# Will this change to a Trainium2 kernel pass its check?

The kernel runs 4 model parts in a row (falcon, t5enc, olmo, t5dec) on the 8 cores of one Trainium2 chip. It is written with Tile and Bass and kept as a source tree under src/, which a build step joins into one file. The check builds it, runs it in the instruction-level simulator with the race detector on, and compares the outputs with a reference. The source before the change passes.

## The change

~~~diff
--- a/src/olmo/ffn.py
+++ b/src/olmo/ffn.py
@@ -47,7 +47,7 @@
     s.products(ps[:], pairs, first=ks[0] == 0, last=ks[-1] == FT - 1)
 def down_copy(s, ps, i, n, c=0):
     w = ps.shape[1]
-    evacuate(s, "dve" if (n + c) % 2 and i == 0 else "act", s.part[i][n][:, c * w : (c + 1) * w], ps[:])
+    evacuate(s, "dve" if (n + c) % 2 else "act", s.part[i][n][:, c * w : (c + 1) * w], ps[:])
 def down_late_last(s, i, ns, banks):
     ps = {n: s.bank(b, [P, 512], F32, "dn") for n, b in zip(ns, banks)}
     for ks in (range(0, 4), range(4, 6), range(6, FT)):
--- a/src/t5dec/self_attention.py
+++ b/src/t5dec/self_attention.py
@@ -19,12 +19,13 @@
 def x_transposed(st):
     banks = [st.bank(4 + part, [P, 8, T], BF, f"hps{part}") for part in range(2)]
     transpose_gained(st, banks, st.tile("hT", [P, KD, T]), st.x, st.g_a)
-def x_scales(st, ssq, bank):
+def x_scales(st, ssq):
     rs, scale = (st.tile(name, [P, 1], F32) for name in ("rs1", "scale1"))
     inv_sqrt_on_act(st, rs[:], ssq[:], 1.0 / D, EPS)
     st.nc.vector.tensor_scalar(out=scale[:], in0=rs[:], scalar1=0.125, scalar2=None, op0=ALU.mult)
+def x_scale_rows(st, bank):
     ps = st.bank(bank, [P, T], name="rsb1_ps")
-    column_to_rows(st, ps[:], [rs[:]], st.consts.identf[:], st.tile("rsb1", [P, T], F32)[:])
+    column_to_rows(st, ps[:], [st.rs1[:]], st.consts.identf[:], st.tile("rsb1", [P, T], F32)[:])
 def own_x_columns(st):
     cols, ps = st.xs[:].rearrange("t (q m) -> t m q", m=2), st.bank(5, [P, 2, T], BF, "xsps")
     st.transpose(ps, st.tile("xsT", [P, 2, T]), [cols[:, m, :] for m in range(2)])
@@ -96,8 +97,9 @@
 def self_attention(st, warm_k, warm_s, warm_v):
     ssq = x_squares(st)
     x_transposed(st)
+    x_scales(st, ssq)
     self_qk(st, "qsT", "wq", 2)
-    x_scales(st, ssq, 5)
+    x_scale_rows(st, 5)
     self_qk(st, "ksT", "wk", 3, scaled=True)
     st.keep_warm(warm_k, bank=0)
     prob, sums = self_softmax(st, self_scores(st))
~~~

## Review

The change moves x_scales ahead of self_qk for "wq", splits off x_scale_rows with bank 5, and drops the i == 0 condition in down_copy. What does src/t5dec/self_attention.py show about banks, tiles and order around these calls?

~~~text
$ cat -n src/t5dec/self_attention.py | sed -n '1,80p'
1	from src.common.arena import flat
2	from src.common.exchange import gather_slots
3	from src.common.hw import ALU, BF, CW, D, F32, KD, P, half_rows
4	from src.common.norms import column_to_rows, inv_sqrt_on_act, square_sums
5	from src.common.products import evacuate, onto_tokens, times_rows, transpose_gained
6	from src.common.softmax import exponents, negated_row_max, open_with_mask
7	from src.t5dec.config import EPS, HL, T
8	def gains(st, name, shape, pattern, bank):
9	    n = shape[1]
10	    ps = st.bank(bank, shape, name=f"{name}_ps")
11	    cols = st.t[f"{name}_row"][:].rearrange(pattern, k=n)
12	    for k in range(n):
13	        st.products(ps[:, k : k + 1], [(cols[:, k, :], st.consts.ones[0:1, 0:1])], first=k == 0, last=k == n - 1)
14	    evacuate(st, "dve", st.tile(name, shape, F32)[:], ps[:])
15	def x_squares(st):
16	    ssq = st.tile("ssq1", [P, 1], F32)
17	    square_sums(st, ssq[:], st.x, flat(st.v))
18	    return ssq
19	def x_transposed(st):
20	    banks = [st.bank(4 + part, [P, 8, T], BF, f"hps{part}") for part in range(2)]
21	    transpose_gained(st, banks, st.tile("hT", [P, KD, T]), st.x, st.g_a)
22	def x_scales(st, ssq, bank):
23	    rs, scale = (st.tile(name, [P, 1], F32) for name in ("rs1", "scale1"))
24	    inv_sqrt_on_act(st, rs[:], ssq[:], 1.0 / D, EPS)
25	    st.nc.vector.tensor_scalar(out=scale[:], in0=rs[:], scalar1=0.125, scalar2=None, op0=ALU.mult)
26	    ps = st.bank(bank, [P, T], name="rsb1_ps")
27	    column_to_rows(st, ps[:], [rs[:]], st.consts.identf[:], st.tile("rsb1", [P, T], F32)[:])
28	def own_x_columns(st):
29	    cols, ps = st.xs[:].rearrange("t (q m) -> t m q", m=2), st.bank(5, [P, 2, T], BF, "xsps")
30	    st.transpose(ps, st.tile("xsT", [P, 2, T]), [cols[:, m, :] for m in range(2)])
31	def self_qk(st, name, w, bank, scaled=False):
32	    ps, w = st.bank(bank, [P, 2, T], name=f"{name}ps"), st.t[w]
33	    st.project(ps, w, st.hT)
34	    out = st.tile(name, [P, 2, T])
35	    if scaled:
36	        times_rows(st, out[:], ps[:], st.rsb1[:])
37	    else:
38	        evacuate(st, "act", out[:], ps[:])
39	def self_v(st, bank, between):
40	    ps = st.bank(bank, [P, CW], name="vsps")
41	    st.products(ps[:], onto_tokens(st.hT, st.wv, range(0, KD // 2)), last=False)
42	    result = between()
43	    st.products(ps[:], onto_tokens(st.hT, st.wv, range(KD // 2, KD)), first=False)
44	    evacuate(st, "act", st.tile("vs", [P, CW])[:], ps[:], gain=st.rs1[:])
45	    return result
46	def weight_by_head(st, sums, bank):
47	    nc = st.nc
48	    rinv, rb = st.tile("ss_rinv", [P, HL], F32), st.tile("ss_rb", [P, HL, 32], F32)
49	    nc.vector.reciprocal(rinv[:], sums[:])
50	    nc.vector.tensor_copy(out=rb[:], in_=rinv[:].unsqueeze(2).broadcast_to([P, HL, 32]))
51	    ps = st.bank(bank, [P, T], name="ss_rps")
52	    nc.tensor.transpose(ps[:], rb[:].rearrange("t h i -> t (h i)"), st.consts.identf[:])
53	    rq = st.tile("ss_rq", [P, T], F32)
54	    evacuate(st, "act", rq[:], ps[:])
55	    return rq
56	def self_scores(st):
57	    scores = [st.bank(2 + par, [P, 2, P], name=f"ss{par}") for par in range(2)]
58	    for par in range(2):
59	        open_with_mask(st, scores[par][:], heads=2)
60	    for pair in range(2):
61	        for par in range(2):
62	            rows = half_rows(par)
63	            qk = [(st.qsT[rows, pair, :], st.ksT[rows, pair, :])]
64	            st.products(scores[par][:, pair, :], qk, first=False, last=pair == 1)
65	    return scores
66	def self_softmax(st, scores):
67	    nm, bias, sums = (st.tile(name, [P, HL], F32) for name in ("ss_nm", "ss_bias", "ss_sum"))
68	    prob, scale = st.tile("ss_p", [P, HL, P]), st.scale1[:]
69	    for par in range(2):
70	        of_par = lambda t: t[:].rearrange("p (pair par) -> p par pair", par=2)[:, par, :]
71	        negated_row_max(st, of_par(nm), scores[par][:])
72	        evacuate(st, "dve", of_par(bias), of_par(nm), gain=scale)
73	        for pair in range(2):
74	            h = 2 * pair + par
75	            one = slice(h, h + 1)
76	            exponents(st, prob[:, h, :], scores[par][:, pair, :], scale=scale, bias=bias[:, one], sums=sums[:, one])
77	    return prob, sums
78	def self_probT(st, prob, sums):
79	    rq = weight_by_head(st, sums, 4)
80	    pps = st.bank(5, [P, HL, T], BF, "ss_pps")
~~~

Lines 22 to 27 hold x_scales with bank 5 for rsb1_ps, and line 20 puts hps1 in bank 5. The other half of the change is in src/olmo/ffn.py: down_copy at line 50 writes s.part[i][n] on act for i == 1, and the change lets dve take odd n + c. Who calls down, down_late_last and down_copy, and what reads part?

~~~text
$ grep -rnE 'down\(|down_late_last|down_copy|\.part\b|"part|down_sum' src
src/schedule.py:28:    with falcon.exchange_down():
src/schedule.py:29:        x = falcon.down()
src/t5dec/layer.py:47:        loads = [load for n in range(4) for load in gate_up(self, n)] + down(self, DOWN_AHEAD)
src/t5dec/layer.py:52:        self.stream(down(self, DOWN_BEHIND), behind=copied, desc=FREE, name="t5dec_down")
src/t5dec/plan.py:40:def down(st, parts):
src/olmo/layer.py:12:from src.olmo.ffn import down, down_late_last, finish_hidden, gate_up, gate_up_open
src/olmo/layer.py:143:            self.ex.broadcast("yown", self.y_own[i][:], self.ys[i][:], settle="part", **TO_OWNERS)
src/olmo/layer.py:148:        self.part = [self.tiles([f"part{i}_{n}" for n in range(4)], [P, 512]) for i in range(NT)]
src/olmo/layer.py:149:        down_late_last(self, 0, (0, 1, 2), (0, 1, 2))
src/olmo/layer.py:152:                down(self, 0, n, (n,))
src/olmo/layer.py:153:            send_partials(self, 0, n, "part0")
src/olmo/layer.py:155:        self.ex.arrive("part0", [self.part_all0])
src/olmo/layer.py:156:        down(self, 1, 0, (5,))
src/olmo/layer.py:157:        send_partials(self, 1, 0, "part1")
src/olmo/layer.py:159:        down(self, 1, 1, (6,))
src/olmo/layer.py:160:        send_partials(self, 1, 1, "part1")
src/olmo/layer.py:161:        down(self, 1, 2, (7, 2))
src/olmo/layer.py:162:        send_partials(self, 1, 2, "part1")
src/olmo/layer.py:163:        self.ex.arrive("part1", self.part_all1[:3])
src/olmo/layer.py:165:            down(self, 1, 3, (5, 3), part)
src/olmo/layer.py:166:            send_partials(self, 1, 3, "part13", slice(part * CW, (part + 1) * CW))
src/olmo/layer.py:167:        self.ex.arrive("part13", self.part_all1[3:])
src/olmo/layer.py:177:        self.ex.settle("part")
src/olmo/final.py:7:    part = s.part[i][n][:, cols]
src/olmo/final.py:9:        s.ex.broadcast(name, s.part_all1[n][:, cols], part, settle="part", rearrange="R (S t) f -> S (R t) f")
src/olmo/final.py:13:        s.ex.broadcast(name, s.part_all0[b::8, :, :], block, settle="part", rearrange="R (S t) c -> S t R c")
src/olmo/plan.py:12:    **{f"part{i}_{n}": 188 + 4 * i + n for i in range(NT) for n in range(4)},
src/olmo/plan.py:24:BEHIND = {"y0": "ssq", "part0": "mix0", "part1": "mix1", "x": "ssq"}
src/olmo/attention.py:58:    s.ex.gather(f"mix{i}", flat(s.mix_all[i], keep=2), flat(mt), settle="part", **COLUMNS)
src/olmo/ffn.py:38:def down(s, i, n, banks, part=None):
src/olmo/ffn.py:42:        down_sum(s, ps, i, n * 512 + c * w, range(FT))
src/olmo/ffn.py:43:        down_copy(s, ps, i, n, c)
src/olmo/ffn.py:44:def down_sum(s, ps, i, lo, ks):
src/olmo/ffn.py:48:def down_copy(s, ps, i, n, c=0):
src/olmo/ffn.py:50:    evacuate(s, "dve" if (n + c) % 2 and i == 0 else "act", s.part[i][n][:, c * w : (c + 1) * w], ps[:])
src/olmo/ffn.py:51:def down_late_last(s, i, ns, banks):
src/olmo/ffn.py:55:            down_sum(s, ps[n], i, n * 512, ks)
src/olmo/ffn.py:57:                down_copy(s, ps[n], i, n)
src/olmo/qkv.py:54:    send_sums(s, "ssq", ps, s.tile("statT", [4, P], F32), s.ssq_all, settle="part")
src/olmo/oproj.py:21:    s.ex.gather(f"y{i}", s.y_all[i][:], ys[:], settle="part", **COLUMNS)
(55 lines in all)
~~~

The calls for i == 1 lie in src/olmo/layer.py lines 156 to 166, and part lives in 188 + 4*i + n of src/olmo/plan.py. What stands around these calls: bank numbers and other work on dve?

~~~text
$ cat -n src/olmo/layer.py | sed -n '90,169p'
90	        row_max(self, 0, 1)
91	        exponents(self, 0, 0)
92	        exponents(self, 0, 1)
93	        row_max(self, 1, 0)
94	        project(self, self.vps[1], "w_v", 1, range(5, 11))
95	        self.keep_warm(1, 1)
96	        normalize(self, 0, 0)
97	        normalize(self, 0, 1)
98	        exponents(self, 1, 0)
99	        row_max(self, 1, 1)
100	        exponents(self, 1, 1)
101	        probs_T(self, 0, (4, 1))
102	        mix_heads(self, 0, (2, 3))
103	        project(self, self.vps[1], "w_v", 1, range(11, KD))
104	        evacuate(self, "act", self.v[1][:], self.vps[1][:])
105	        self.tile("x2T", [P, KD, T])
106	        self.keep_warm(1, 0)
107	        normalize(self, 1, 0)
108	        normalize(self, 1, 1)
109	        probs_T(self, 1, (4, 5))
110	        mix_heads(self, 1, (6, 7))
111	        make_late_matrices(self)
112	    def output_projection(self, fill):
113	        x_part(self, 0, (0, 1, 2, 3))
114	        fill(1, 6)
115	        fill(2, 7)
116	        o_project(self, 0, (4, 5))
117	        o_project(self, 1, (4, 5))
118	        x_part(self, 1, (6, 7))
119	        fill(3, 5)
120	        x_part(self, 1, (4,), first=2)
121	        fill(4, 5)
122	        loads = [*self.gate_up[GATE_UP_EARLY:], *down_loads(self)]
123	        self.stream(loads, behind=self.ex.arrived["y0"], in_flight=IN_FLIGHT, name="olmo_down")
124	        keep_warm_in(self, self.x2ps[1, 0][:], 3)
125	    def hidden(self, store_late, load_next):
126	        y_norm(self, 0)
127	        y_parts(self, 0)
128	        x_part(self, 1, (5,), first=3)
129	        store_late()
130	        early, late = range(0, 4), range(4, 8)
131	        gate_up_open(self, early)
132	        gate_up(self, early, range(0, 2), slice(0, P))
133	        y_norm(self, 1)
134	        y_parts(self, 1)
135	        gate_up(self, early, range(0, 2), slice(P, T))
136	        gate_up_open(self, late)
137	        gate_up(self, late, range(0, 2))
138	        gate_up(self, range(0, 8), range(2, 14))
139	        load_next()
140	        self.nc.scalar.preload_act_table_set("silu_and_others")
141	        finish_hidden(self, range(14, KD))
142	        for i in range(NT):
143	            self.ex.broadcast("yown", self.y_own[i][:], self.ys[i][:], settle="part", **TO_OWNERS)
144	        self.ex.arrive("yown", self.y_own, hold=True)
145	    def down_product(self, load_more):
146	        self.nc.scalar.preload_act_table_set("natural_log_exp_and_others")
147	        self.tile("late", [P, 4, CW], F32)
148	        self.part = [self.tiles([f"part{i}_{n}" for n in range(4)], [P, 512]) for i in range(NT)]
149	        down_late_last(self, 0, (0, 1, 2), (0, 1, 2))
150	        for n in range(4):
151	            if n == 3:
152	                down(self, 0, n, (n,))
153	            send_partials(self, 0, n, "part0")
154	        load_more(self.ex.last_send)
155	        self.ex.arrive("part0", [self.part_all0])
156	        down(self, 1, 0, (5,))
157	        send_partials(self, 1, 0, "part1")
158	        own_rows(self, 4)
159	        down(self, 1, 1, (6,))
160	        send_partials(self, 1, 1, "part1")
161	        down(self, 1, 2, (7, 2))
162	        send_partials(self, 1, 2, "part1")
163	        self.ex.arrive("part1", self.part_all1[:3])
164	        for part in range(2):
165	            down(self, 1, 3, (5, 3), part)
166	            send_partials(self, 1, 3, "part13", slice(part * CW, (part + 1) * CW))
167	        self.ex.arrive("part13", self.part_all1[3:])
168	    def final_rows(self, begin_next, load_more):
169	        begin_next(0)
~~~

Lines 156 to 166 show copies for i == 1 with own_rows after the arrival of "part0" between them, so the copies of n = 1, of n = 2 with c = 1 and of n = 3 part 0 change engine. What do send_partials and own_rows do in src/olmo/final.py?

~~~text
$ cat -n src/olmo/final.py | sed -n '1,80p'
1	from src.common.arena import view
2	from src.common.hw import CW, D, ENG, F32, N_CORES, P
3	from src.common.norms import inv_sqrt_on_act, square_sums
4	from src.common.products import scaled_plus, times
5	from src.olmo.config import EPS, NT, TOK, YC, YW
6	def send_partials(s, i, n, name, cols=slice(0, 512)):
7	    part = s.part[i][n][:, cols]
8	    if i:
9	        s.ex.broadcast(name, s.part_all1[n][:, cols], part, settle="part", rearrange="R (S t) f -> S (R t) f")
10	        return
11	    for b in (2 * n, 2 * n + 1):
12	        block = part[:, (b - 2 * n) * CW : (b - 2 * n + 1) * CW]
13	        s.ex.broadcast(name, s.part_all0[b::8, :, :], block, settle="part", rearrange="R (S t) c -> S t R c")
14	def add_partials(s, ps):
15	    s.products(ps[:], ((s.consts.ident[:], s.part_all0[:, r, :]) for r in range(N_CORES)))
16	def fold_partials(s, ps):
17	    blocks = lambda b: s.part_all1[b // 2][:, b % 2 * CW : (b % 2 + 1) * CW]
18	    s.products(ps[:], ((s.fold[:, 8 - b : 8 - b + P], blocks(b)) for b in range(8)))
19	def own_rows(s, bank):
20	    ps, ss = s.bank(bank, [P, NT], F32, "oss"), s.tile("oss", [P, NT], F32)
21	    for i in range(NT):
22	        pairs = ((s.blk[:], s.y_own[i][:, c : c + 1]) for c in range(YC, YW))
23	        s.products(ps[:, i : i + 1], pairs, first=i == 0, last=i == NT - 1)
24	    inv_sqrt_on_act(s, ss[:], ps[:], 1.0 / D, EPS)
25	    for i in range(NT):
26	        scaled_plus(s, s.late[:, i, :], view(s.y_own[i], 0, [CW]), ss[:, i : i + 1], s.xown[:, i, :])
27	def square_rows(s, y, i):
28	    st = s.fs[i] = s.tile(f"fs{i}", [P, 2], F32)
29	    square_sums(s, st[:, 0:1], y, s.tile("junk", [P, CW])[:])
30	    times(s, s.late[:, 2 + i, :], y, s.gm[:])
31	def norm_and_add(s, i, bank, out):
32	    st, tot = s.fs[i], s.bank(bank, [P, 1], F32, "ft")
33	    s.products(tot[:], [(s.blk[:], st[:, 0:1])])
34	    inv_sqrt_on_act(s, st[:, 1:2], tot[:], 1.0 / D, EPS)
35	    scaled_plus(s, out, s.late[:, 2 + i, :], st[:, 1:2], s.late[:, i, :])
36	def rows_to_rank0(s):
37	    def store(lo, hi):
38	        at = P + lo * TOK
39	        dst = s.out[at : at + (hi - lo) * TOK, :].rearrange("(r t) (b c) -> (t b) r c", t=TOK, b=8)
40	        s.nc.sync.dma_start(dst, s.rows1[:, lo:hi, :])
41	    pieces, cuts = [(slice(0, CW), s.rows1[:, 0, :])], ((0, 1), (1, 4), (4, 8))
42	    s.ex.to_rank0("rows", s.rows1, pieces, cuts, store=store, engines=(ENG.Pool, ENG.SP))
~~~

The first part of src/t5dec/self_attention.py imports evacuate, used by down_copy as well, from src/common/products.py. What does that file show of evacuate on act and on dve?

~~~text
$ cat -n src/common/products.py | sed -n '1,80p'
1	from src.common.hw import ACTF, ALU, KD, P
2	def accumulate(layer, out, pairs, *, first=True, last=True, each=None, **how):
3	    pairs = list(pairs)
4	    assert pairs
5	    for n, (lhsT, rhs) in enumerate(pairs):
6	        start, stop = first and n == 0, last and n == len(pairs) - 1
7	        inst = layer.nc.tensor.matmul(out, lhsT=lhsT, rhs=rhs, start=start, stop=stop, **how)
8	        if each:
9	            each(inst)
10	    return inst
11	def onto_columns(w, x, m, ks=range(KD)):
12	    return ((w[:, k, m * P : (m + 1) * P], x[:, k, :]) for k in ks)
13	def onto_every(w, x, n, j, ks=range(KD)):
14	    w = w[:].rearrange("p k (q n) -> p k n q", n=n)
15	    return ((w[:, k, j, :], x[:, k, :]) for k in ks)
16	def onto_tokens(x, w, ks=range(KD)):
17	    return ((x[:, k, :], w[:, k, :]) for k in ks)
18	def keep_warm(layer, bank, n):
19	    ident = layer.consts.ident[:]
20	    for _ in range(n):
21	        layer.nc.tensor.matmul(bank, ident, ident.unsqueeze(1).to_broadcast([P, 4, P]), start=True, stop=True)
22	def keep_warm_in(layer, bank, n):
23	    rhs = layer.consts.ident[:].unsqueeze(1).to_broadcast([P, 4, P])
24	    for _ in range(n):
25	        layer.nc.tensor.matmul(bank, layer.consts.zeros, rhs, start=False, stop=False, skip_group_check=True)
26	def transpose_blocks(layer, out, blocks, ident=None):
27	    for n, block in enumerate(blocks):
28	        layer.nc.tensor.transpose(out[:, n, :], block, layer.consts.ident[:] if ident is None else ident)
29	def transpose_out(layer, ps, out, blocks, split=(("dve", 0),), ident=None):
30	    transpose_blocks(layer, ps, blocks, ident)
31	    ends = [at for _, at in split[1:]] + [ps.shape[1]]
32	    for (engine, lo), hi in zip(split, ends):
33	        if lo < hi:
34	            evacuate(layer, engine, out[:, lo:hi, :], ps[:, lo:hi, :])
35	def turn_blocks(layer, out, blocks, *, first=True, last=True):
36	    for n, block in enumerate(blocks):
37	        start = first and n == 0
38	        layer.nc.tensor.matmul(
39	            out[:, n, :], block, layer.consts.ident[:], start=start, stop=last, skip_group_check=True
40	        )
41	def evacuate(layer, engine, out, src, gain=None, bias=None):
42	    act, dve = layer.nc.scalar, layer.nc.vector
43	    if engine == "act":
44	        if bias is not None:
45	            return act.activation(out, src, ACTF.Identity, bias=bias, scale=1.0 if gain is None else gain)
46	        if gain is not None:
47	            return act.activation(out, src, ACTF.Copy, scale=gain)
48	        return act.copy(out, src)
49	    if gain is None and bias is None:
50	        return dve.tensor_copy(out, src)
51	    if gain is None:
52	        return dve.tensor_scalar(out, src, bias, None, ALU.add)
53	    if bias is None:
54	        return dve.tensor_scalar(out, src, gain, None, ALU.mult)
55	    return dve.tensor_scalar(out, src, gain, bias, ALU.mult, ALU.add)
56	def plus(layer, out, a, b):
57	    return layer.nc.vector.tensor_tensor(out=out, in0=a, in1=b, op=ALU.add)
58	def times(layer, out, a, b):
59	    return layer.nc.vector.tensor_tensor(out=out, in0=a, in1=b, op=ALU.mult)
60	def scaled_plus(layer, out, x, scale, y):
61	    layer.nc.vector.scalar_tensor_tensor(out=out, in0=x, scalar=scale, in1=y, op0=ALU.mult, op1=ALU.add)
62	def gelu(layer, out, x, bias=0.0):
63	    return layer.nc.scalar.activation(out=out, in_=x, func=ACTF.Gelu_apprx_tanh, bias=bias)
64	def times_rows(layer, out, ps, rows):
65	    return times(layer, out, ps, rows.unsqueeze(1).broadcast_to(list(out.shape)))
66	def gain_blocks(layer, out, src, gains):
67	    times(layer, out, src, gains.unsqueeze(2).broadcast_to(list(out.shape)))
68	def transpose_gained(layer, banks, out, x, gains, columns=None, acts=0):
69	    slots = x.rearrange("t (d k) -> t k d", k=KD)
70	    for half, ps in enumerate(banks):
71	        transpose_blocks(layer, ps, [slots[:, 8 * half + n, :] for n in range(8)])
72	    gain_blocks(layer, out[:, 0:8, :], banks[0], gains[:, 0:8])
73	    for n in range(acts):
74	        evacuate(layer, "act", out[:, 8 + n, :], banks[1][:, n, :], gain=columns[:, 8 + n : 9 + n])
75	    gain_blocks(layer, out[:, 8 + acts :, :], banks[1][:, acts:, :], gains[:, 8 + acts :])
~~~

evacuate differs by engine at lines 41 to 55; send_partials calls ex.broadcast with settle "part", and own_rows puts scaled_plus on nc.vector. How does src/common/exchange.py route a broadcast?

~~~text
$ cat -n src/common/exchange.py | sed -n '1,80p'
1	from contextlib import contextmanager
2	from concourse import bass
3	from src.common.arena import flat
4	from src.common.hw import ENG, N_CORES, WHOLE_CHIP
5	from src.common.routes import arms, engines_to, mask_of
6	COLUMNS = dict(repeat="R p f -> S p R f")
7	ROWS = dict(repeat="R p f -> S (R p) f")
8	SPREAD = dict(repeat="R (i j) f -> S (R i) (j f)", sizes={"i": 16, "j": 8})
9	TO_OWNERS = dict(rearrange="R (S t) c -> S (t R) c")
10	class Group:
11	    def __init__(self, slot):
12	        self.slot, self.due, self.sources = slot, [0] * N_CORES, [[] for _ in range(N_CORES)]
13	class Exchange:
14	    def __init__(self, tc, cc, number):
15	        self.tc, self.nc, self.cc, self.number = tc, tc.nc, cc, number
16	        self._free, self._slots, self._groups, self._due = iter(cc.sems), {}, {}, {}
17	        self.arrived = {}
18	    def slot(self, name):
19	        if name not in self._slots:
20	            self._slots[name] = next(self._free)
21	        return self._slots[name]
22	    def share(self, name, other):
23	        self._slots[name] = self._slots[other]
24	    def _owe(self, name, counts):
25	        due = self._due.setdefault(name, [0] * N_CORES)
26	        for rank, count in counts:
27	            due[rank] += count
28	    def _group(self, name):
29	        if name not in self._groups:
30	            self._groups[name] = Group(self.slot(("settle", name)))
31	        return self._groups[name]
32	    def _key(self, name):
33	        return f"sent{self.number}" + ("" if name is None else f".{name}")
34	    def covered(self, inst, name=None):
35	        reason = "the arrivals cover this core's own block"
36	        self.tc.declare_no_dep(inst.ins, group=self._key(name), reason=reason)
37	        return inst
38	    def broadcast(self, name, dst, src, *, settle=None, **pattern):
39	        group = self._group(settle) if settle else None
40	        count = self.cc.remote_dma_broadcast_einops(
41	            dst, src, remote_sem=self.slot(name), local_sem=group and group.slot, **pattern
42	        )
43	        self._owe(name, [(rank, count) for rank in range(N_CORES)])
44	        for rank in range(N_CORES) if group else ():
45	            group.due[rank] += self.nc.gpsimd.remote_dma_broadcast_local_sem_inc
46	            group.sources[rank].append(src)
47	        for key in (self._key(None), self._key(name)):
48	            self.tc.add_to_no_dep_group(key, self.cc.last_trigger.ins)
49	    def gather(self, name, dst, src, *, settle=None, **pattern):
50	        self.broadcast(name, dst, src, settle=settle, **pattern)
51	        self.arrive(name, [dst])
52	    def _post(self, arm, name, moves, group):
53	        to = [[(*arm.to(rank, engines), dst) for rank, dst in dsts] for engines, _, dsts in moves]
54	        local = group and group.slot
55	        if len(moves) == 1 and len(to[0]) == 1:
56	            (engines, src, _), [[(pnc, rid, dst)]] = moves[0], to
57	            return self.cc.remote_dma(
58	                dst, src, remote_sem=self.slot(name), local_sem=local, pid=pnc, routing_id=rid,
59	                dma_engine_mask=mask_of(engines),
60	            )
61	        return self.cc.remote_dma_fused(
62	            [
63	                bass.RemoteDMATransfer(
64	                    dma_engine_mask=mask_of(engines), srcs=[src],
65	                    dsts=[bass.Dst(dst, rid=rid, pnc=pnc, write_sem=self.slot(name).sem) for pnc, rid, dst in dsts],
66	                )
67	                for (engines, src, _), dsts in zip(moves, to)
68	            ],
69	            local_sem=local,
70	        )
71	    def send(self, name, plan, *, settle=None, apart=False):
72	        group = self._group(settle) if settle else None
73	        plans = [plan(rank) for rank in range(N_CORES)]
74	        for rank, moves in enumerate(plans):
75	            used = [e for lane, _, _ in moves for e in lane]
76	            assert len(used) == len({*used}), (rank, used)
77	            for lane, src, dsts in moves:
78	                self._owe(name, [(to, len(lane)) for to, _ in dsts])
79	                if group:
80	                    group.due[rank] += len(lane)
~~~

Exchange lines 38 to 48 route broadcasts through cc with the source AP. Open hazards: bank 5 order between hps1, rsb1_ps and later users; part write order. The placement of tiles is in src/common/arena.py, imported at line 1 of src/t5dec/self_attention.py. What do bank and tile look like there?

~~~text
$ cat -n src/common/arena.py | sed -n '1,80p'
1	from src.common.hw import BF, F32, P, size_of, width
2	KB = 1024
3	SBUF_BYTES = 212_832
4	CONST_BYTES = 2_112
5	TOP = SBUF_BYTES - CONST_BYTES
6	BANKS, BANK_BYTES = 8, 2048
7	LINE = 32
8	def at_kb(kb):
9	    at = int(kb * KB)
10	    assert at == kb * KB and at % LINE == 0, kb
11	    return at
12	def lines(size):
13	    return -(-size // LINE) * LINE
14	class Arena:
15	    def __init__(self, sbuf, psum):
16	        self.sbuf, self.psum, self.rooms = sbuf, psum, []
17	    def tile(self, name, shape, dtype, at, limit=TOP):
18	        size = width(shape, dtype)
19	        assert 0 <= at and at + size <= limit, f"{name}: {at} + {size} is beyond {limit}"
20	        return self.sbuf.tile(list(shape), dtype, name=name, offset=at)
21	    def bank(self, index, shape=(P, 512), dtype=F32, name="bank"):
22	        assert 0 <= index and index * BANK_BYTES + width(shape, dtype) <= BANKS * BANK_BYTES, (name, index)
23	        return self.psum.tile(list(shape), dtype, name=name, offset=index * BANK_BYTES)
24	    def close(self):
25	        for room in self.rooms:
26	            stale = room.places.keys() - room.taken
27	            assert not stale, f"places that nobody took: {sorted(stale)}"
28	class Ring:
29	    def __init__(self, members):
30	        self.members, self.turn = list(members), -1
31	    def next(self):
32	        self.turn = (self.turn + 1) % len(self.members)
33	        return self.members[self.turn]
34	class Plan:
35	    def __init__(self, places, shelves=(), rings=None):
36	        self.places, self.shelves, self.rings = places, shelves, rings or {}
37	        for lo, hi in shelves:
38	            assert at_kb(lo) < at_kb(hi) <= TOP, (lo, hi)
39	class Room:
40	    def __init__(self, arena, plan):
41	        self.arena, self.plan, self.places = arena, plan, plan.places
42	        self.shelves = [[at_kb(lo), at_kb(hi)] for lo, hi in plan.shelves]
43	        self.rings = {name: Ring(banks) for name, banks in plan.rings.items()}
44	        self.shelved, self.turns, self.taken = {}, {}, set()
45	        arena.rooms.append(self)
46	    def _shelve(self, name, size):
47	        for shelf in self.shelves:
48	            if shelf[0] + size <= shelf[1]:
49	                shelf[0] += size
50	                return shelf[0] - size
51	        raise AssertionError(f"no shelf has {size} bytes for {name}: {self.shelves}")
52	    def tile(self, name, shape, dtype=BF, *, place=None, plus=0, bufs=1):
53	        size, key = lines(width(shape, dtype)), place or name
54	        self.taken.add(key)
55	        if key in self.places:
56	            at = at_kb(self.places[key]) + plus
57	            for lo, hi in self.plan.shelves:
58	                assert at + bufs * size <= at_kb(lo) or at >= at_kb(hi), f"{name} reaches into the shelf {lo}..{hi}"
59	        else:
60	            if key not in self.shelved:
61	                self.shelved[key] = self._shelve(key, bufs * size)
62	            at = self.shelved[key]
63	        if bufs > 1:
64	            at += self.turns.setdefault(key, Ring(range(bufs))).next() * size
65	        return self.arena.tile(name, shape, dtype, at)
66	    def bank(self, key, shape=(P, 512), dtype=F32, name=None):
67	        index = self.rings[key].next() if key in self.rings else key
68	        return self.arena.bank(index, shape, dtype, name or f"bank{index}")
69	def view(tile, offset, shape, dtype=BF):
70	    unit, size = size_of(tile.dtype), width([P, *shape], dtype)
71	    assert offset % unit == 0 and size % unit == 0, (offset, size)
72	    part = tile[:, offset // unit : (offset + size) // unit]
73	    if dtype != tile.dtype:
74	        part = part.bitcast(dtype)
75	    if len(shape) == 1:
76	        return part
77	    names = "abcd"[: len(shape)]
78	    return part.rearrange(f"p ({' '.join(names)}) -> p {' '.join(names)}", **dict(zip(names[1:], shape[1:])))
79	def flat(ap, keep=1):
80	    names = "abcdef"[: len(ap.shape)]
~~~

Which slots, if any, does the plan of the T5 part, src/t5dec/plan.py, give the tiles ssq1, rs1, scale1, rsb1, qsT and hT?

~~~text
$ cat -n src/t5dec/plan.py | sed -n '1,80p'
1	from src.common.arena import Plan
2	from src.common.hw import CW, D, F32, KD, N_CORES, P
3	from src.common.stream import Load, as_row, weight
4	from src.t5dec.config import FL, HALF, KF, OWN_TILES, RT, S, T
5	PLACES = {
6	    "wq": 104, "wk": 112, "wv": 120, "wck": 128,
7	    "wg0": 104, "wu0": 109, "wg1": 114, "wu1": 119, **{f"cs_p{n}": 124 + 2 * n for n in range(4)},
8	    "cs_pT0": 132, "cs_pT1": 134,
9	    "wcv": 20, "wo": 87, "wcq": 58, "wco": 66, "wd4": 87, "wd5": 89.5, "cs_pT2": 60, "cs_pT3": 62,
10	    **{f"memT{n}": 172 + 4 * n for n in range(RT)}, "wd6": 172, "wd7": 174.5,
11	    **{f"{name}{n}": 177.5 + 0.5 * (3 * n + i) for n in range(5) for i, name in enumerate(("gs", "gl", "us"))},
12	    **{f"mem{n}": 136 + 4 * n for n in range(OWN_TILES)}, "wg2": 136, "wu2": 141, "wg3": 146, "wu3": 151,
13	    **{f"wd{n}": 156 + 2.5 * n for n in range(4)},
14	    "g_a_row": 84, "g_c_row": 84, "g_m_row": 84.5,
15	    "mix1_all": 0, "u1_all": 4, "mix2_all": 8, "u2_all": 12, "outg": 16, "hid_all": 74,
16	    "kT": 28, "hT": 40, "v": 44,
17	}
18	SHELVES = ((48, 58), (166, 172), (96, 104))
19	PLAN = Plan(PLACES, SHELVES, dict(units=(1, 0)))
20	SLOTS = 3 + 4 + 1 + 5 + 4 + 1 + 2
21	def landing_tiles(st):
22	    slots = [KD, T]
23	    st.make(dict(mix1_all=slots, u1_all=slots, u2_all=slots, mix2_all=[2, KD, HALF], hid_all=[KF, T]))
24	    st.tiles(("rows1", "rows2"), [N_CORES, T], F32)
25	    st.arriving = st.lands(st.mix1_all, st.u1_all, st.u2_all, st.mix2_all, st.hid_all, st.rows1, st.rows2)
26	    st.lands(*st.memT[OWN_TILES:], st.tile("outg", [P, N_CORES, CW]))
27	def attention_tiles(st):
28	    st.memT = st.numbered("memT", RT, [P, KD, P])
29	    st.make(dict(xs=[CW], kT=[2, S], v=[RT, CW]))
30	def row(st, name, n):
31	    return [as_row(st.tile(f"{name}_row", [1, n]), st.ins[name][:])]
32	def square(st, name):
33	    return [weight(st, name, [P, KD, CW], name[0] + "_" + name[1:])]
34	def memory(st, n):
35	    return [Load(st.tile(f"mem{n}", [P, D]), st.ins["mem"][P * n : P * n + P, :])]
36	def gate_up(st, n):
37	    cut = slice(4 * n, 4 * n + 4)
38	    parts = (("wg", "w_gate"), ("wu", "w_up"))
39	    return [weight(st, f"{t}{n}", [P, 4, FL], src, cut=cut) for t, src in parts]
40	def down(st, parts):
41	    return [weight(st, f"wd{n}", [P, 5, CW], "w_down", cut=slice(5 * n, 5 * n + 5)) for n in parts]
42	def first_loads(st):
43	    return row(st, "g_a", D) + memory(st, 0) + square(st, "wck") + memory(st, 1)
44	def projection_loads(st):
45	    return square(st, "wq") + square(st, "wk")
46	def more_loads(st):
47	    loads = square(st, "wv") + memory(st, 2) + row(st, "g_c", CW) + row(st, "g_m", CW) + square(st, "wcv")
48	    return loads + memory(st, 3) + square(st, "wo")
49	def cross_loads(st):
50	    return square(st, "wcq") + square(st, "wco")
~~~

In arena.py lines 46 to 65 a tile without a place takes the first shelf with room in order of first request, so moving rs1 and scale1 ahead of qsT shifts offsets; plan.py line 18 has three shelves. The calls in src/t5dec/layer.py take part in deciding the shelf order. Which tiles are asked for there before self_attention?

~~~text
$ cat -n src/t5dec/layer.py | sed -n '1,80p'
1	from src.common.exchange import gather_slots
2	from src.common.handover import own_columns
3	from src.common.hw import KD, P
4	from src.common.program import Layer
5	from src.common.stream import BUSY, FREE
6	from src.t5dec.config import (
7	    DOWN_AHEAD, DOWN_BEHIND, T, UNITS_A, UNITS_B, UNITS_C, WARM_K, WARM_MIX2, WARM_S, WARM_U2, WARM_V, half,
8	)
9	from src.t5dec.cross_attention import cross_attention
10	from src.t5dec.ffn import hidden_tiles, output, slots_part
11	from src.t5dec.memory import memory_units, share_tiles
12	from src.t5dec.plan import (
13	    PLAN, SLOTS, attention_tiles, cross_loads, down, first_loads, gate_up, landing_tiles, more_loads, projection_loads,
14	)
15	from src.t5dec.project import gained, project_residual, residual_by_token, send_square_sums
16	from src.t5dec.self_attention import gains, self_attention
17	class Decoder(Layer):
18	    covers = True
19	    def __init__(self, program, ins, out):
20	        super().__init__(program, ins, out, PLAN)
21	    def load_first(self):
22	        self.stream(first_loads(self), desc=BUSY, name="t5dec_first")
23	    def load_more(self, behind):
24	        self.stream(projection_loads(self), behind=behind, desc=BUSY, name="t5dec_qkv")
25	    def load_rest(self, behind):
26	        self.stream(more_loads(self), behind=behind, desc=BUSY, name="t5dec_more")
27	    def begin(self, part):
28	        if part == 0:
29	            attention_tiles(self)
30	        memory_units(self, UNITS_A[part])
31	        if part == 1:
32	            gains(self, "g_a", [P, KD], "o (p k) -> o k p", 5)
33	    def exchange(self, also, slots):
34	        landing_tiles(self)
35	        self.lands(*also)
36	        return self.block(SLOTS + slots)
37	    def self_attention(self, x):
38	        [self.x] = x.tiles
39	        own_columns(self, "vector", self.xs[:], self.x)
40	        self_attention(self, WARM_K, WARM_S, WARM_V)
41	        self.stream(cross_loads(self), behind=self.ex.arrived["mix1"], desc=BUSY, name="t5dec_cross")
42	        memory_units(self, UNITS_B)
43	        share_tiles(self)
44	        self._project_self()
45	    def cross_attention(self):
46	        self.ex.settle("shared")
47	        loads = [load for n in range(4) for load in gate_up(self, n)] + down(self, DOWN_AHEAD)
48	        self.stream(loads, behind=self.ex.arrived["q1"], desc=FREE, name="t5dec_up")
49	        cross_attention(self)
50	        self.keep_warm(WARM_MIX2, 3)
51	        x2n, copied = self._project_cross()
52	        self.stream(down(self, DOWN_BEHIND), behind=copied, desc=FREE, name="t5dec_down")
53	        self.keep_warm(WARM_U2, 3)
54	        return x2n
55	    def feed_forward(self, x2n):
56	        hidden_tiles(self)
57	        output(self, x2n)
58	    def _project_self(self):
59	        def send(m, u):
60	            if m == 1:
61	                gather_slots(self.ex, "u1", self.u1_all, u)
62	        x0g = gained(self, "x0g", self.xsT, self.g_c)
63	        parts = [(slice(0, T), lambda k: self.mix1_all[:, k, :])]
64	        self.x1, sq = project_residual(self, "o", "wo", parts, self.xsT, x0g, self.g_c, (2, 3), send)
65	        memory_units(self, UNITS_C[0])
66	        send_square_sums(self, "o", sq, 4, "q1", self.rows1)
67	        gained(self, "x1g", self.x1, self.g_m)
68	        memory_units(self, UNITS_C[1])
69	    def _project_cross(self):
70	        def send(m, u):
71	            gather_slots(self.ex, f"u2{m}", slots_part(self.u2_all, m), u[:, m, :])
72	        parts = [(half(a), lambda k, a=a: self.mix2_all[:, a, k, :]) for a in range(2)]
73	        x2, sq = project_residual(self, "co", "wco", parts, self.x1, self.x1g, self.g_m, (2, 4), send)
74	        send_square_sums(self, "co", sq, 5, "q2", self.rows2)
75	        return residual_by_token(self, x2, (0, 1))
~~~

layer.py of T5 lists begin, then landing_tiles, then self_attention. How do tile, make and tiles in src/common/program.py size requests and set attributes such as rs1?

~~~text
$ cat -n src/common/program.py | sed -n '1,80p'
1	from contextlib import contextmanager
2	from src.common import exchange, products
3	from src.common.arena import Arena, Room
4	from src.common.constants import Constants
5	from src.common.hw import BF, ENG, F32, P
6	from src.common.routes import CoreIds, on_rank0
7	from src.common.stream import Stream
8	class Program:
9	    def __init__(self, tc, sbuf, psum):
10	        self.tc, self.nc = tc, tc.nc
11	        self.arena = Arena(sbuf, psum)
12	        self.consts = Constants(tc.nc, self.arena)
13	        self.ids = CoreIds(tc.nc)
14	        self.stream = Stream(tc)
15	        self.blocks = 0
16	@contextmanager
17	def opened(tc):
18	    with (
19	        tc.sbuf_pool(name="arena", bufs=1) as sbuf,
20	        tc.psum_pool(name="banks", bufs=1) as psum,
21	        tc.manual_schedule(),
22	    ):
23	        program = Program(tc, sbuf, psum)
24	        yield program
25	        program.arena.close()
26	class Layer:
27	    def __init__(self, program, ins, out, plan):
28	        self.program, self.tc, self.nc = program, program.tc, program.nc
29	        self.ins, self.out, self.t, self.landings = ins, out, {}, []
30	        self.consts, self.ids, self.stream = program.consts, program.ids, program.stream
31	        self.room = Room(program.arena, plan)
32	    def __getattr__(self, name):
33	        try:
34	            return self.__dict__["t"][name]
35	        except KeyError:
36	            raise AttributeError(f"neither an attribute nor a tile: {name}") from None
37	    def tile(self, name, shape, dtype=BF, **where):
38	        self.t[name] = self.room.tile(name, shape, dtype, **where)
39	        return self.t[name]
40	    def tiles(self, names, shape, dtype=BF):
41	        return [self.tile(name, shape, dtype) for name in names]
42	    def numbered(self, name, n, shape, dtype=BF):
43	        return self.tiles([f"{name}{i}" for i in range(n)], shape, dtype)
44	    def make(self, shapes, dtype=BF):
45	        for name, shape in shapes.items():
46	            self.tile(name, [P, *shape], dtype)
47	    def lands(self, *tiles):
48	        self.landings += tiles
49	        return tiles[0] if len(tiles) == 1 else list(tiles)
50	    def bank(self, key, shape=(P, 512), dtype=F32, name=None):
51	        return self.room.bank(key, shape, dtype, name)
52	    covers = False
53	    ex = None
54	    def products(self, out, pairs, **how):
55	        return products.accumulate(self, out, pairs, each=self.ex.covered if self.covers and self.ex else None, **how)
56	    def project(self, out, w, x, columns=(0, 1), **how):
57	        for n, m in enumerate(columns):
58	            last = self.products(out[:, n, :], products.onto_columns(w, x, m), **how)
59	        return last
60	    def transpose(self, ps, out, blocks, split=(("dve", 0),)):
61	        products.transpose_out(self, ps, out, blocks, split)
62	    def keep_warm(self, n, bank):
63	        products.keep_warm(self, self.bank(bank, [P, 4, P], name="warm")[:], n)
64	    def scoped(self, tag, emit):
65	        def run(*args):
66	            with self.nc.named_scope(tag):
67	                return emit(*args)
68	        return run
69	    def store(self, dst, src):
70	        on_rank0(self.tc, (ENG.SP,), lambda: self.nc.sync.dma_start(out=dst, in_=src))
71	    @contextmanager
72	    def block(self, slots):
73	        landings, self.landings = self.landings, []
74	        with exchange.opened(self.program, slots, landings) as self.ex:
75	            yield
~~~

program.py lines 17 to 22 use manual_schedule. Does docs limit the waits of one instruction on several engines, such as a send of part1 n = 2 after act and dve?

~~~text
$ grep -rnE '(one|single|two|several|more than one|multiple|extra) (semaphore )?waits?\b|waits? per instruction|manual_schedule' docs
(library or docs, not printed)
~~~

docs/trainium-docs/programming-models/02-tile.md line 184 says that a manual region opened without engines=, as here, keeps the written order on all engines, while Tile still adds the waits for data; the grep showed no limit on waits. Does docs say how a tile at a fixed offset waits for the earlier users of its bytes?

~~~text
$ grep -rnE 'offset=N|offset=|same bytes|overlap.*tile' docs/trainium-docs/programming-models/02-tile.md
(library or docs, not printed)
~~~

The Tile page, line 48, says the first write of an offset tile waits for the last use of the tiles written before it on its bytes, and line 303 that Tile orders a PE and a DVE access to one bank if both belong to one tensor. One point stays open: no line read states a limit on the engines one send may wait for.

## Verdict

1. The change moves three i == 1 copies from act to dve (n = 1; n = 2, c = 1; n = 3, c = 0), and rs1 and scale1 ahead of qsT.
2. Sends: the n = 2 broadcast (layer.py 162) now reads halves written by act and dve. program.py 21 keeps written order and Tile adds data waits. Pool order of the sends and all settle counts are unchanged. That Tile accepts two writers is likely; no limit was read.
3. Engine order: on dve, own_rows (final.py 26) stands before the n = 1 copy. It waits for act and PE work and for yown, sent at layer.py 143, before the down product. The held yown arrival precedes all part1 sends, unchanged. No wait found points to a later send, so no cycle.
4. Banks 6, 2 and 5 are tiles at bank offsets; Tile orders PE and dve accesses to a bank if both belong to one tensor. evacuate uses tensor_copy on dve, as for i == 0.
5. Shelf: rs1, scale1 and qsT swap places inside the first 10 KB shelf; the requests before them fill far less, so no boundary falls between. Earlier tiles there are waited for by Tile; between the old and new place self_qk uses hT, wq, qsT and, in bank 2, qsTps.
6. rsb1_ps stays in bank 5 after hps1, and self.tile sets st.rs1 before x_scale_rows.
7. The heaviest risk is step 2, left likely; the outcome is a pass.

Forecast: passes.

## The check

~~~text
tile_stack_falcon_t5_olmo_t5dec_b.py: 49 modules, 3268 lines
Relative error of output 0 in the simulator: 4.741e-03
Relative error of output 1 in the simulator: 6.352e-03
Relative error of output 2 in the simulator: 7.200e-03
Relative error of output 3 in the simulator: 8.178e-03
1 passed
~~~

## What the pass rests on

The check passed, so two writers of the n = 2 source are accepted. The new dve copies rest on the wait of a send for the writers of its source. Does lib/concourse say whether declare_no_dep, used in covered at exchange.py line 36, also drops the wait of a later send on that instruction?

~~~text
$ grep -rnE 'declare_no_dep|add_to_no_dep_group' lib/concourse
(library or docs, not printed)
~~~

The search pointed to lib/concourse/tile_rust.pyi lines 703 to 717 and did not show the answer. Which direction of dependency does declare_no_dep drop?

~~~text
$ cat -n lib/concourse/tile_rust.pyi | sed -n '690,769p'
(library or docs, not printed)
~~~

Lines 703 to 726 of lib/concourse/tile_rust.pyi give from_inst and to_inst but do not say the direction in words; a from/to pair exists besides the group form. Where does src use declare_no_dep?

~~~text
$ grep -rnE 'declare_no_dep|no_dep' src
src/common/order.py:20:            self.tc.declare_no_dep(one.ins, writer, reason="it is never read")
src/common/exchange.py:36:        self.tc.declare_no_dep(inst.ins, group=self._key(name), reason=reason)
src/common/exchange.py:48:            self.tc.add_to_no_dep_group(key, self.cc.last_trigger.ins)
src/common/exchange.py:86:                    self.tc.declare_no_dep(sent.ins, group=self._key(None), reason="it shares no bytes with them")
~~~

The direction stays open; docs may name it. What does docs say on declare_no_dep, and which of the two instructions loses its wait?

~~~text
$ grep -rnE declare_no_dep docs
(library or docs, not printed)
~~~

The Tile page, line 276, explains the lines that tile_follow prints: the instruction on the left is the one that depends, and -/-> marks a declare_no_dep. That from_inst is the left one is likely, so the send goes first. Line 327 warns that a declare_no_dep that starts from or points to a tile write (in PSUM, also a read) may take away more than the named wait: further accesses, and a tile placed later on the same bytes, may lose theirs. The wait of the part1 n = 1 send for its dve copy is taken away. Does the run then read bytes of another tensor?

The n = 1 broadcast of part1 is issued by Pool and reads part1_1, which the change lets dve write. Its wait for that dve copy, added by Tile as a data dependency, is now the order between the two; the earlier n = 0 send waits for an act copy, which does not cover dve. Without the wait Pool issues the send right behind n = 0, likely before the n = 1 products are done, so the DMA should read bytes that were last written through an earlier tensor at 193 KB, or race with the copy.

~~~diff
--- a/src/olmo/ffn.py
+++ b/src/olmo/ffn.py
@@ -47,7 +47,7 @@
     s.products(ps[:], pairs, first=ks[0] == 0, last=ks[-1] == FT - 1)
 def down_copy(s, ps, i, n, c=0):
     w = ps.shape[1]
-    evacuate(s, "dve" if (n + c) % 2 else "act", s.part[i][n][:, c * w : (c + 1) * w], ps[:])
+    s.copied = evacuate(s, "dve" if (n + c) % 2 else "act", s.part[i][n][:, c * w : (c + 1) * w], ps[:])
 def down_late_last(s, i, ns, banks):
     ps = {n: s.bank(b, [P, 512], F32, "dn") for n, b in zip(ns, banks)}
     for ks in (range(0, 4), range(4, 6), range(6, FT)):
--- a/src/olmo/final.py
+++ b/src/olmo/final.py
@@ -7,6 +7,8 @@
     part = s.part[i][n][:, cols]
     if i:
         s.ex.broadcast(name, s.part_all1[n][:, cols], part, settle="part", rearrange="R (S t) f -> S (R t) f")
+        if n == 1:
+            s.tc.declare_no_dep(s.ex.last_send.ins, s.copied.ins, reason="the send may leave before the copy")
         return
     for b in (2 * n, 2 * n + 1):
         block = part[:, (b - 2 * n) * CW : (b - 2 * n + 1) * CW]
~~~

The build should succeed and the run should stop at the DMA of the n = 1 part1 send in src/olmo/final.py line 9, a bad read of part1_1 while its bytes still belong to an earlier tensor.

~~~text
tile_stack_falcon_t5_olmo_t5dec_b.py: 49 modules, 3270 lines
E   concourse.bass_interp.WorkerFailure: Worker process crashed during simulation: 1 (exit code 1), 4 (exit code 1), 6 (exit code 1), 7 (exit code 1)
E   Worker 1 raised RuntimeError: Attempt to read data for sbuf tensor part1_1_19238 (id: 422) accessed memory that's potentially conflicting with
E     - yn1_18866 (debug: Some(OpDebugInfo(OpDebugInfoData { op_name: None, tensorizer_id: None, filename: Some("tile_stack_falcon_t5_olmo_t5dec_b.py"), lineno: Some(48), bass_funcname: Some("common_arena__Arena.tile"), kernel_name: Some("test_tile_stack_falcon_t5_olmo_t5dec_b:timed_kernel/olmo.hidden"), 
E    [len(self.mem_ids) = 554]
E   caused by RuntimeError: in instruction I-19329: OpDebugInfo(OpDebugInfoData { op_name: None, tensorizer_id: None, filename: Some("tile_stack_falcon_t5_olmo_t5dec_b.py"), lineno: Some(315), bass_funcname: Some("common_exchange__Exchange.broadcast"), kernel_name: Some("test_tile_stack_falcon_t5_olmo_t5dec_b:timed_kernel/olmo.down_product"), 
E   (The other workers' errors are in this exception's `raised`, and on stderr.)
1 failed
~~~

## Why

In src/olmo/ffn.py, down_copy moves three i == 1 copies from act to dve, among them the one that fills part1_1. The broadcast in send_partials (src/olmo/final.py) reads that tile as its source. The changed kernel passed. With one declare_no_dep naming the n = 1 send and that copy, worker 1 stopped at an instruction of Exchange.broadcast: its read of part1_1 met bytes potentially conflicting with yn1. That bears out the send's reliance on its order behind the copy; whether the declaration removed further waits is not isolated. Nor do the runs isolate the other moved copies, the two-engine source of n = 2, or the T5 reordering.

In these runs, the n = 1 send held with its dependency on its copy left in place, on act or dve, and failed once the dve version declared it away.

Read before the verdict: src/t5dec/self_attention.py:1-80, src/olmo/layer.py:90-169, src/olmo/final.py:1-80, src/common/products.py:1-80, src/common/exchange.py:1-80, src/common/arena.py:1-80, src/t5dec/plan.py:1-80, src/t5dec/layer.py:1-80, src/common/program.py:1-80.
